# Will this change to a Trainium2 kernel pass its check?

The kernel runs 4 model parts in a row (deberta, fastc, griffin, zamba) on the 8 cores of one Trainium2 chip. It is written with Tile and Bass and kept as a source tree under src/, which a build step joins into one file. The check builds it, runs it in the instruction-level simulator with the race detector on, and compares the outputs with a reference. The source before the change passes.

## The change

~~~diff
--- /dev/null
+++ b/src/common/early.py
@@ -0,0 +1,3 @@
+def writes(engine, *tensors):
+    engine.clobber_nop([engine.lower_ap(t[:]) for t in tensors])
+
--- a/src/common/sems.py
+++ b/src/common/sems.py
@@ -1,10 +1,11 @@
 from types import SimpleNamespace
 COUNTS = {"pe": 6, "act": 5, "dve": 7, "pool": 4}
-NORM = {"tallied": "dve", "rooted": "pool", "shifted": "dve", "centred_d": "dve", "centred_a": "act", "flipped": "pe", "fed_d": "dve", "fed_a": "act"}
+NORM = {"tallied": ("dve", 3), "rooted": ("pool", 0), "shifted": ("dve", 4), "centred_d": ("dve", 5), "centred_a": ("act", 3),
+        "flipped": ("pe", 5), "fed_d": ("dve", 6), "fed_a": ("act", 4)}
 class Sems:
     def __init__(self, tc):
         for engine, count in COUNTS.items():
             setattr(self, engine, [tc.alloc_semaphore(f"{engine}{i}") for i in range(count)])
-        self.small = [tc.alloc_semaphore(f"small{i}") for i in range(9)]
-        self.norm = SimpleNamespace(**{name: tc.alloc_semaphore(name) for name in NORM})
+        self.small = [tc.alloc_semaphore(f"small{i}") for i in range(7)]
+        self.norm = SimpleNamespace(**{name: getattr(self, engine)[i] for name, (engine, i) in NORM.items()})
 
--- a/src/deberta/attend.py
+++ b/src/deberta/attend.py
@@ -1,5 +1,5 @@
 from concourse import bass, mybir
-from src.common import softmax, stream
+from src.common import early, softmax, stream
 from src.common.arena import P
 from src.common.window import LEFT
 from src.deberta.config import E, KC
@@ -28,6 +28,8 @@
         (filed, 2): [d.v[:], *arena.held(6, 7)],
     }
     with g.tc.tile_critical(name="de_attend", done=done):
+        early.writes(g.nc.scalar, d.p, d.stat, d.pt)
+        early.writes(g.nc.vector, d.stat, d.pt)
         score(g, 0, scored, raised)
         score(g, 1, scored, raised)
         value(g, valued)
--- a/src/deberta/load.py
+++ b/src/deberta/load.py
@@ -34,7 +34,7 @@
     items = [(d.far_b[:], hankel(g, d.far_b, 1, 384 - 384 * odd)), g.c.core()]
     items += [(d.xr[at : at + n, :], w("x")[bass.ds(first, n), :]) for first, n, at in window.pieces(g.c.pid)]
     items += [(d.flat[LANES[i] : LANES[i] + 1, :], w(n)[:].unsqueeze(0)) for n, i in {"b_o": B_O, "b_down": B_DOWN, **WIDE}.items()]
-    stream.bring(g, "de_small", g.sem.small[7], nc.sync, items)
+    stream.bring(g, "de_small", g.sem.small[4], nc.sync, items)
     stream.feed(g, W_O, W_UP + 2)
 def hankel(g, out, row, first):
     far = g.ins["deberta_pos_bias"]
--- a/src/fastc/attend.py
+++ b/src/fastc/attend.py
@@ -1,4 +1,4 @@
-from src.common import clock, softmax, stream
+from src.common import clock, early, softmax, stream
 from src.common.window import OWN, ROWS
 from src.fastc.config import D, E, HEADS, KC, STREAM, piece_of
 from src.fastc.plan import FLAT, W_MID
@@ -23,6 +23,9 @@
         (inverted, HEADS + 1): [f.stat[:], g.c.eye2[:]],
     }
     with g.tc.tile_critical(name="fc_attend", done=done):
+        early.writes(g.nc.scalar, f.p, f.stat)
+        early.writes(g.nc.vector, f.diag, f.stat)
+        early.writes(g.nc.gpsimd, f.diag)
         clock.keep(g, 6, 4)
         score(g, 0, scored, raised)
         for s in range(HEADS + 3):
--- a/src/fastc/half.py
+++ b/src/fastc/half.py
@@ -1,5 +1,5 @@
 from concourse import mybir
-from src.common import clock, ffn, norms, stream
+from src.common import clock, early, ffn, norms, stream
 from src.common.window import ROWS
 from src.fastc.config import D, EPS, EPS2, FC, KC, STREAM
 from src.fastc.plan import COLS, F1_DOWN, F1_UP, F2_DOWN, F2_UP, FLAT
@@ -7,7 +7,10 @@
 HALVES = (slice(0, 256), slice(256, 512))
 def norm(g, n, v, ready, eps, gain, bias, out, warm=7):
     f, s = g.fastc, g.sem.norm
+    early.writes(g.nc.gpsimd, f.mv)
+    early.writes(g.nc.scalar, out)
     norms.moments(g, n, [(v, ready)], f.bn, f.mv, eps)
+    early.writes(g.nc.vector, f.cen, out)
     norms.centre(g, n, [("dve", v[:, half], f.cen[:, half]) for half in HALVES], f.mv)
     clock.keep(g, 6, warm)
     parts = (((0, 1), 4, (s.centred_d, 2 * n + 1), "act"), ((2, 3), 5, (s.centred_d, 2 * n + 2), "dve"))
--- a/src/fastc/load.py
+++ b/src/fastc/load.py
@@ -14,7 +14,7 @@
     items += [(f.flat[LANES[lane] : LANES[lane] + 1, :], w(n)[:].unsqueeze(0)) for n, lane in FLAT.items()]
     for first, n, at in window.pieces(g.c.pid):
         items += [(f.turn[at : at + n, i, :], w(name)[bass.ds(first, n), :]) for i, name in enumerate(("cos", "sin"))]
-    stream.bring(g, "fc_small", g.sem.small[8], g.nc.sync, items)
+    stream.bring(g, "fc_small", g.sem.small[5], g.nc.sync, items)
 def late(g):
     flat = g.deberta.flat
     items = [(flat[LANES[i] : LANES[i] + 1, 0:D], g.ins["fastc_" + n][:].unsqueeze(0)) for n, i in WIDE.items()]
--- a/src/fastc/sends.py
+++ b/src/fastc/sends.py
@@ -4,7 +4,7 @@
     return [*(t[:] for t in g.fastc.kts), *(t[0:OWN, :, :] for t in g.fastc.vs)]
 def keys(g, x):
     f = g.fastc
-    for kind, i in (("k", 0), ("k", 1), ("v", 0), ("k", 2), ("v", 1), ("v", 2)):
+    for kind, i in (("k", 0), ("k", 1), ("k", 2), ("v", 0), ("v", 1), ("v", 2)):
         first, count = PIECES[i]
         src = f.own[i][:] if kind == "k" else f.v[MINE, first * 128 : (first + count) * 128]
         x.gather(i + 3 * (kind == "v"), src, "R p f -> S p R f")
--- a/src/griffin/mlp.py
+++ b/src/griffin/mlp.py
@@ -1,5 +1,5 @@
 from concourse import mybir
-from src.common import clock, stream
+from src.common import clock, early, stream
 from src.common.arena import BF16
 from src.griffin.config import D, HALF, KD, KF, OWN, ROW_PIECES
 from src.griffin.plan import W_DOWN, W_MLP
@@ -14,6 +14,8 @@
         (met, KF): [hid[:], r.act[:], *arena.held(0, 2), *(arena.held(4, 5) if h == 0 else [])],
     }
     with g.tc.tile_critical(name=f"gr_wide{h}", done=done):
+        early.writes(nc.scalar, r.act)
+        early.writes(nc.vector, hid)
         if h == 0:
             clock.keep(g, 6, 14)
             for piece in range(len(ROW_PIECES)):
@@ -43,6 +45,8 @@
         (kept, KD // 2): [part[:], *arena.held(5, 7)],
     }
     with g.tc.tile_critical(name=f"gr_narrow{h}", done=done):
+        early.writes(nc.scalar, part)
+        early.writes(nc.vector, part)
         for j in range(KD):
             out = arena.bank(4 + j % 4)[:, 0:HALF]
             engine, copy, sem = (nc.vector, nc.vector.tensor_copy, kept) if j % 2 else (nc.scalar, nc.scalar.copy, moved)
--- a/src/griffin/recur.py
+++ b/src/griffin/recur.py
@@ -1,5 +1,5 @@
 from concourse import mybir
-from src.common import clock, stream
+from src.common import clock, early, stream
 from src.common.window import OWN
 from src.griffin.config import GROUPS, HALVES, MAIN, SIDE_BY_SIDE, TAIL, TAIL_AT
 from src.griffin.plan import W_U
@@ -25,12 +25,15 @@
         (mixed, 4): [r.gate[:], r.side_own[:], r.tail_side[:], r.mix[:], r.tail_mix[:]],
     }
     with g.tc.tile_critical(name="gr_recur", done=done):
+        early.writes(g.nc.scalar, r.keep, r.gate, r.th, r.feed)
+        early.writes(g.nc.vector, r.keep, r.gate, r.feed, r.mix, r.tail_mix)
         clock.keep(g, 7, 4)
         for piece in range(len(GROUPS)):
             gates(g, piece, made)
         for h in range(2):
             bend(g, h, made, bent, raised)
             shrink(g, h, bent, raised, capped, squared, opened)
+        for h in range(2):
             trail(g, h, squared, opened, rooted, fed, run_, mixed)
 def gates(g, piece, made):
     pe, r, chunks, close = g.nc.tensor, g.griffin, GROUPS[piece], piece == len(GROUPS) - 1
--- a/src/griffin/rows.py
+++ b/src/griffin/rows.py
@@ -1,5 +1,5 @@
 from concourse import bass, mybir
-from src.common import clock, stream
+from src.common import clock, early, stream
 from src.common.arena import BF16
 from src.griffin.config import CHUNKS, CUT, D, EPS, IN, KD, OWN, ROW_PIECES, SIDE_BY_SIDE
 from src.griffin.plan import G_M, W_GATE, W_O
@@ -32,6 +32,8 @@
         (filed, 1): [r.xt[:], *arena.held(2)],
     }
     with g.tc.tile_critical(name="gr_rows", done=done):
+        early.writes(nc.scalar, r.sq2, r.ss)
+        early.writes(nc.vector, r.ss, r.xh)
         add_up(g, outs, w, summed)
         for h in range(2):
             nc.scalar.wait_ge(summed, h + 1)
--- a/src/zamba/enter.py
+++ b/src/zamba/enter.py
@@ -1,5 +1,5 @@
 from concourse import mybir
-from src.common import clock, stream
+from src.common import clock, early, stream
 from src.zamba import links
 from src.zamba.config import BLOCKS, EPS, GET, HEADS, IN, K, PUT, T, TAPS
 from src.zamba.plan import U_COLS, W_U, W_Z
@@ -50,6 +50,8 @@
         (valued, 2 * HEADS): [z.v[:], z.by[:], *arena.held(4, 5)],
     }
     with g.tc.tile_critical(name="za_in", done=done):
+        early.writes(nc.scalar, z.dt, z.u)
+        early.writes(nc.vector, z.root, z.diag, z.scale, z.dt, z.raw, z.gate)
         clock.keep(g, 7, 16)
         for n in range(3):
             make(g, n, slots, made, scaled)
~~~

## Review

The change merges the norm semaphores into engine lists, moves small indices, reorders gathers and adds early writes. Which lines of src use the sem lists, norm and small?

~~~text
$ grep -rnE 'sem\.|sems\.|Sems|small\[|\.norm\b' src
src/main.py:6:from src.common.sems import Sems
src/main.py:22:    g.sem = Sems(tc)
src/griffin/recur.py:12:    made = g.sem.pe[0]
src/griffin/recur.py:13:    bent, raised, rooted = g.sem.act[:3]
src/griffin/recur.py:14:    capped, squared, opened, fed, run_, mixed = g.sem.dve[:6]
src/griffin/mlp.py:9:    made, bent, met = g.sem.pe[0], g.sem.act[0], g.sem.dve[0]
src/griffin/mlp.py:38:    summed, moved, kept = g.sem.pe[1], g.sem.act[1], g.sem.dve[1]
src/griffin/mlp.py:68:    summed, filed = g.sem.pe[0], g.sem.act[0]
src/griffin/mlp.py:81:    turned, written = g.sem.pe[1], g.sem.act[1]
src/griffin/rows.py:12:    summed, turned = g.sem.pe[:2]
src/griffin/rows.py:13:    squared, halved, copied, filed = g.sem.act[:4]
src/griffin/rows.py:14:    added, scaled, kept, gained = g.sem.dve[:4]
src/griffin/rows.py:15:    rooted = g.sem.pool[0]
src/griffin/enter.py:12:    turned, squared, shrunk, gained, rooted = g.sem.pe[0], g.sem.act[0], *g.sem.dve[:2], g.sem.pool[0]
src/griffin/enter.py:39:    made, swept = g.sem.pe[:2]
src/griffin/enter.py:40:    filed, sided = g.sem.act[:2]
src/griffin/enter.py:41:    edged, cut = g.sem.dve[:2]
src/griffin/enter.py:69:    r, copied = g.griffin, g.sem.dve[2]
src/griffin/load.py:24:    stream.bring(g, "gr_small", g.sem.small[2], g.nc.sync, items)
src/griffin/load.py:28:    softened = g.sem.act[0]
src/griffin/load.py:29:    tapped, halved = g.sem.dve[:2]
src/griffin/load.py:46:    dve, r, packed, w = g.nc.vector, g.griffin, g.sem.dve[3], stream.slot(g, W_GATE)
src/deberta/mix.py:10:    summed, picked, s = *g.sem.pe[:2], g.sem.norm
src/deberta/mix.py:11:    spread_a, spread_d = g.sem.act[0], g.sem.dve[0]
src/deberta/project.py:11:    turned, projected = g.sem.pe[:2]
src/deberta/project.py:12:    laid_a, keyed = g.sem.act[:2]
src/deberta/project.py:13:    laid_d, queried, listed, packed_d = g.sem.dve[:4]
src/deberta/project.py:14:    packed = g.sem.pool[0]
src/deberta/ffn.py:10:    pe, s = nc.tensor, g.sem.norm
src/deberta/ffn.py:11:    grouped, summed = g.sem.pe[:2]
src/deberta/ffn.py:12:    lit = g.sem.act[0]
src/deberta/ffn.py:13:    kept, shaped = g.sem.dve[:2]
src/deberta/ffn.py:58:    dve.wait_ge(g.sem.norm.rooted, 1)
src/deberta/attend.py:11:    valued, scored, turned, mixed = g.sem.pe[:4]
src/deberta/attend.py:12:    raised, moved, stored = g.sem.act[:3]
src/deberta/attend.py:13:    peaked, inverted, kept, filed, closed = g.sem.dve[:5]
src/deberta/attend.py:14:    scaled = g.sem.pool[0]
src/deberta/load.py:13:        stream.bring(g, f"de_x{i}", g.sem.small[4 + i], act, [((d.x0, d.x1, d.x2)[i][:], view)])
src/deberta/load.py:20:    out, sem = g.deberta.w_qkv[n], (g.sem.small[2], g.sem.small[3], g.ring.landed[W_QKV])[n]
src/deberta/load.py:28:    stream.bring(g, "de_rows", g.sem.small[0], nc.sync, rows)
(89 lines in all)
~~~

deberta/load.py line 13 uses small[4 + i], which the moved de_small (4) and fc_small (5) now share. What does src/main.py do with the semaphores?

~~~text
$ cat -n src/main.py | sed -n '1,80p'
1	from types import SimpleNamespace
2	from concourse import mybir
3	from src import schedule
4	from src.common import stream
5	from src.common.arena import Arena
6	from src.common.sems import Sems
7	from src.deberta import config as deberta
8	from src.griffin import config as griffin
9	from src.zamba import config as zamba
10	ALL = ("core_a", "core_b", "hbm")
11	PAIR = ("core_a", "core_b")
12	def input_shard_spec():
13	    spec = {}
14	    spec.update(deberta.spec(ALL, PAIR))
15	    spec.update(griffin.spec(ALL, PAIR))
16	    spec.update(zamba.spec(ALL, PAIR))
17	    return spec
18	def tile_stack_deberta_fastc_griffin_zamba_kernel(tc, ins, outs):
19	    nc = tc.nc
20	    arena = Arena(nc)
21	    g = SimpleNamespace(nc=nc, tc=tc, ins=ins, outs=outs, arena=arena)
22	    g.sem = Sems(tc)
23	    g.ring = stream.ring(nc, tc, arena)
24	    order = mybir.EngineType
25	    with tc.manual_schedule(engines={order.SP, order.Activation, order.DVE, order.Pool}):
26	        schedule.run(g)
~~~

The section semantics should be in the docs. Which lines of docs speak of done and clobber_nop?

~~~text
$ grep -rnE 'clobber|done=|tile_critical' docs
(library or docs, not printed)
~~~

Line 3 of src/main.py imports a schedule module. In which order does it run the phases that share the small, norm and engine semaphores?

~~~text
$ cat -n src/schedule.py | sed -n '1,80p'
1	from concourse import mybir
2	from src.common import stream, tables
3	from src.common.arena import BF16, WORK
4	from src.common.consts import Consts
5	from src.common.exchange import Exchange
6	from src.common.window import OWN
7	from src.deberta import attend as de_attend, ffn as de_ffn, load as de_load, mix as de_mix, plan as de_plan, project as de_project, sends as de_sends
8	from src.fastc import attend as fc_attend, close as fc_close, conv as fc_conv, half as fc_half, load as fc_load, plan as fc_plan, project as fc_project, sends as fc_sends
9	from src.griffin import enter as gr_enter, load as gr_load, mlp as gr_mlp, plan as gr_plan, recur as gr_recur, rows as gr_rows, sends as gr_sends
10	from src.zamba import close as za_close, enter as za_enter, load as za_load, mix as za_mix, plan as za_plan, sends as za_sends
11	ACT = mybir.ActivationFunctionType
12	def place(g):
13	    g.loads = de_plan.loads(g.ins) | fc_plan.loads(g.ins) | gr_plan.loads(g.ins)
14	    shift = lambda plan, by: {n: (at + by, *rest) for n, (at, *rest) in plan.items()}
15	    fc_at = max(de_plan.END, za_plan.END)
16	    gr_at = fc_at + fc_plan.END
17	    work = gr_at + gr_plan.END
18	    lay = lambda name, consts, at, plan: g.arena.lay(name, shift(consts, at) | shift(plan, work), WORK)
19	    g.deberta = lay("de", de_plan.CONSTS, 0, de_plan.WORK)
20	    g.fastc = lay("fc", fc_plan.CONSTS, fc_at, fc_plan.WORK)
21	    fc_plan.pieces(g.fastc)
22	    g.griffin = lay("gr", gr_plan.CONSTS, gr_at, gr_plan.WORK)
23	    gr_plan.pieces(g.griffin)
24	    g.zamba = lay("za", za_plan.CONSTS, 0, za_plan.WORK)
25	    za_plan.pieces(g.zamba)
26	    dram = lambda name, shape: g.nc.dram_tensor(name, shape, BF16)
27	    g.y_all = [dram("y0_all", [8, OWN, 768]), dram("y1_all", [8, OWN, 512]), dram("y2_all", [512, 8, 128])]
28	def run(g):
29	    place(g)
30	    g.c = Consts(g.nc, g.arena)
31	    g.c.index()
32	    de_load.first(g)
33	    g.c.made()
34	    g.loads |= za_plan.loads(g.ins, g.c.pid)
35	    de_load.slots(g)
36	    de_load.run(g)
37	    deberta(g)
38	    fastc(g)
39	    griffin(g)
40	    zamba(g)
41	def deberta(g):
42	    de_project.run(g)
43	    g.c.turned()
44	    fc_load.run(g)
45	    with Exchange(g.tc, de_sends.heads_outs(g)) as x:
46	        de_attend.run(g)
47	        de_sends.heads(g, x)
48	    stream.sent(g, 1.0)
49	    g.c.picks()
50	    fc_load.clear(g)
51	    gr_load.clear(g)
52	    tables.fetch(g, ACT.Gelu_apprx_tanh)
53	    de_mix.run(g)
54	    stream.feed(g, 5, 11)
55	    fc_load.prepare(g)
56	    de_ffn.run(g)
57	    stream.feed(g, 12, 14)
58	    gr_load.run(g)
59	    tables.fetch(g, ACT.Silu)
60	def fastc(g):
61	    fc_half.run(g, 1)
62	    tables.fetch(g, ACT.Exp)
63	    fc_load.late(g)
64	    za_load.run(g)
65	    with Exchange(g.tc, fc_sends.keys_outs(g)) as x:
66	        fc_project.run(g)
67	        fc_sends.keys(g, x)
68	    stream.sent(g, 1.5)
69	    fc_attend.run(g)
70	    stream.feed(g, 15, 22)
71	    tables.fetch(g, ACT.Sigmoid)
72	    fc_conv.run(g, (g.griffin.rows, g.griffin.cols, gr_plan.NCOLS))
73	    stream.feed(g, 23, 24)
74	    fc_half.run(g, 2)
75	    stream.feed(g, 25, 27)
76	def griffin(g):
77	    gr_load.prepare(g)
78	    tables.fetch(g, ACT.Gelu_apprx_tanh)
79	    with Exchange(g.tc, gr_sends.u_outs(g) + fc_sends.rows_outs(g)) as x:
80	        fc_close.run(g)
~~~

schedule.py showed the phase order; the docs grep pointed to 02-tile.md lines 118 to 180 for sections with done. When may two sections share a semaphore?

~~~text
$ cat -n docs/trainium-docs/programming-models/02-tile.md | sed -n '116,186p'
(library or docs, not printed)
~~~

The half-step norm of fastc also aliases engine lists. Do fastc/half.py's sections use any handle twice once norm names map to engine lists?

~~~text
$ cat -n src/fastc/half.py | sed -n '1,75p'
1	from concourse import mybir
2	from src.common import clock, ffn, norms, stream
3	from src.common.window import ROWS
4	from src.fastc.config import D, EPS, EPS2, FC, KC, STREAM
5	from src.fastc.plan import COLS, F1_DOWN, F1_UP, F2_DOWN, F2_UP, FLAT
6	ACT = mybir.ActivationFunctionType
7	HALVES = (slice(0, 256), slice(256, 512))
8	def norm(g, n, v, ready, eps, gain, bias, out, warm=7):
9	    f, s = g.fastc, g.sem.norm
10	    norms.moments(g, n, [(v, ready)], f.bn, f.mv, eps)
11	    norms.centre(g, n, [("dve", v[:, half], f.cen[:, half]) for half in HALVES], f.mv)
12	    clock.keep(g, 6, warm)
13	    parts = (((0, 1), 4, (s.centred_d, 2 * n + 1), "act"), ((2, 3), 5, (s.centred_d, 2 * n + 2), "dve"))
14	    norms.flip(g, n, f.cen[:], parts, out, f.cols[:, COLS[gain] : COLS[gain] + KC], f.cols[:, COLS[bias] : COLS[bias] + KC])
15	def norm_done(g, out):
16	    f, s = g.fastc, g.sem.norm
17	    return {
18	        (s.tallied, 3): [f.bn[:]],
19	        (s.rooted, 1): [g.c.root[:]],
20	        (s.centred_d, 2): [f.mv[:]],
21	        (s.flipped, 2): [f.cen[:], g.c.eye[:], g.c.ones[:], *g.arena.held(6)],
22	        (s.fed_a, 2): [out[:], *g.arena.held(4)],
23	        (s.fed_d, 2): [out[:], f.cols[:], *g.arena.held(5)],
24	    }
25	def fed(g):
26	    s = g.sem.norm
27	    return (s.fed_a, 1), (s.fed_a, 2), (s.fed_d, 1), (s.fed_d, 2)
28	def run(g, n):
29	    f, arena, pe = g.fastc, g.arena, g.nc.tensor
30	    grouped, summed = g.sem.pe[:2]
31	    lit = g.sem.act[0]
32	    first_up, first_down = (F1_UP, F1_DOWN) if n == 1 else (F2_UP, F2_DOWN)
33	    w_up, w_down = ([stream.slot(g, at + i) for i in range(2)] for at in (first_up, first_down))
34	    total = arena.bank(STREAM)[0:ROWS, :]
35	    x = g.deberta.y[:, 0:D]
36	    done = norm_done(g, f.ht) | {
37	        (grouped, 2): [w_up[0][:]],
38	        (grouped, 4): [f.ht[:], w_up[1][:]],
39	        (lit, 4): [f.cols[:], *arena.held(0, 2)],
40	        (summed, 1): [*([g.deberta.y[:], g.c.eye2[:]] if n == 1 else []), f.hid[:], f.flat[:], g.c.pick[:], *arena.held(STREAM), *(w[:] for w in w_down)],
41	    }
42	    with g.tc.tile_critical(name=f"fc_half{n}", done=done):
43	        if n == 1:
44	            pe.matmul(total, lhsT=g.c.eye2[0:ROWS, 0:ROWS], rhs=x, start=True, stop=False)
45	        v, eps = (x, EPS) if n == 1 else (total, EPS2)
46	        norm(g, 0, v, None, eps, f"g_f{n}", f"b_f{n}", f.ht, 6 if n == 1 else 7)
47	        up = lambda k, i: w_up[i // 8][:, k * 1024 + i % 8 * 128 : k * 1024 + i % 8 * 128 + 128]
48	        bias = f.cols[:, COLS[f"b_f{n}up"] : COLS[f"b_f{n}up"] + FC]
49	        ffn.rise(g, f.ht, fed(g), up, bias, ACT.Silu, f.hid, (0, 1, 2, 3), {8: first_up}, grouped, lit)
50	        down = lambda i, j: w_down[i // 8][:, i % 8 * D : i % 8 * D + D]
51	        ffn.fall(g, f.hid, [total], down, n == 2, {0: first_up + 1, 8: first_down, 15: first_down + 1}, lit, False)
52	        pe.matmul(total, lhsT=g.c.pick[:, FLAT[f"b_f{n}down"], 0:ROWS], rhs=f.flat[:], start=False, stop=True, skip_group_check=n == 2).then_inc(summed, 1)
~~~

The docs (02-tile.md) say that the values in done= count from the section's entry, so that sections can share a semaphore. Hazard A: recur.py now runs both shrinks before trail; which waits and scratch tiles does that disturb?

~~~text
$ cat -n src/griffin/recur.py | sed -n '9,88p'
9	flat = lambda t: t[:].rearrange("p r t -> p (r t)")
10	def run(g):
11	    r, arena = g.griffin, g.arena
12	    made = g.sem.pe[0]
13	    bent, raised, rooted = g.sem.act[:3]
14	    capped, squared, opened, fed, run_, mixed = g.sem.dve[:6]
15	    done = {
16	        (made, 6): [*(t[:] for t in r.us), r.w_gate[:], r.w_gate_tail[:], r.flat[:], g.c.ones[:], *arena.held(7)],
17	        (bent, 6): [r.half[:], *arena.held(0, 2, 4, 5)],
18	        (raised, 4): [r.th[:], r.decay[:]],
19	        (rooted, 4): [],
20	        (capped, 4): [],
21	        (squared, 4): [],
22	        (opened, 4): [r.u_own[:], r.tail_u[:]],
23	        (fed, 4): [],
24	        (run_, 4): [r.keep[:], r.feed[:]],
25	        (mixed, 4): [r.gate[:], r.side_own[:], r.tail_side[:], r.mix[:], r.tail_mix[:]],
26	    }
27	    with g.tc.tile_critical(name="gr_recur", done=done):
28	        clock.keep(g, 7, 4)
29	        for piece in range(len(GROUPS)):
30	            gates(g, piece, made)
31	        for h in range(2):
32	            bend(g, h, made, bent, raised)
33	            shrink(g, h, bent, raised, capped, squared, opened)
34	            trail(g, h, squared, opened, rooted, fed, run_, mixed)
35	def gates(g, piece, made):
36	    pe, r, chunks, close = g.nc.tensor, g.griffin, GROUPS[piece], piece == len(GROUPS) - 1
37	    us = r.us[piece]
38	    for h in range(2):
39	        for i in range(3):
40	            out = g.arena.bank(3 * h + i)[0 : MAIN if i < 2 else SIDE_BY_SIDE, 0 : 3 * OWN]
41	            for k in chunks:
42	                weights = r.w_gate[:, i, k, :] if i < 2 else r.w_gate_tail[:, k, :]
43	                at = (k - chunks[0]) * OWN
44	                last = pe.matmul(out, lhsT=weights, rhs=us[:, 3 * h : 3 * h + 3, at : at + OWN], start=k == 0, stop=i < 2 and close and k == chunks[-1])
45	                if piece == h == 0 and i == 0:
46	                    stream.free(g, W_U + k, last)
47	                if close and h == i == 0 and k == chunks[0]:
48	                    stream.arrived(g, last)
49	            if close and i == 2:
50	                last = pe.matmul(out, lhsT=r.flat[:, 0:SIDE_BY_SIDE], rhs=g.c.ones[:, 0 : 3 * OWN], start=False, stop=True)
51	            if close:
52	                last.then_inc(made, 1)
53	def bend(g, h, made, bent, raised):
54	    act, r = g.nc.scalar, g.griffin
55	    n = HALVES[h].stop - HALVES[h].start
56	    bank = lambda i: g.arena.bank(3 * h + i)[:, 0:n]
57	    for i, (out, src, bias) in enumerate(((r.keep[BLOCK, 0, HALVES[h]], bank(0)[BLOCK], r.half[BLOCK, 0:1]), (r.gate[BLOCK, 0, HALVES[h]], bank(1)[BLOCK], r.half[BLOCK, 1:2]))):
58	        act.wait_ge(made, 3 * h + i + 1)
59	        act.activation(out, src, ACT.Tanh, scale=0.5, bias=bias).then_inc(bent, 1)
60	    act.wait_ge(made, 3 * h + 3)
61	    act.activation(r.th[:, HALVES[h]], bank(2)[0:SIDE_BY_SIDE], ACT.Tanh, scale=0.5).then_inc(bent, 1)
62	    act.wait_ge(bent, 3 * h + 1)
63	    act.activation(r.keep[BLOCK, 0, HALVES[h]], r.keep[BLOCK, 0, HALVES[h]], ACT.Exp, scale=r.decay[BLOCK, 0:1], bias=r.decay[BLOCK, 0:1]).then_inc(raised, 1)
64	    act.wait_ge(bent, 3 * h + 3)
65	    act.activation(r.keep[TAIL_AT, 1, HALVES[h]], r.th[0:TAIL, HALVES[h]], ACT.Exp, scale=r.decay[0:TAIL, 2:3], bias=r.decay[0:TAIL, 2:3]).then_inc(raised, 1)
66	def shrink(g, h, bent, raised, capped, squared, opened):
67	    dve, r = g.nc.vector, g.griffin
68	    inputs = ((r.gate[BLOCK, 0, HALVES[h]], flat(r.u_own)[BLOCK, HALVES[h]]), (r.th[TAIL_AT, HALVES[h]], flat(r.tail_u)[TAIL_AT, HALVES[h]]))
69	    for i, lanes in enumerate(LANES):
70	        keep = r.keep[lanes, i, HALVES[h]]
71	        dve.wait_ge(raised, 2 * h + i + 1)
72	        dve.tensor_scalar(keep, keep, 1.0, None, ALU.min).then_inc(capped, 1)
73	        gate, u = inputs[i]
74	        dve.wait_ge(bent, 3 * h + 2 + i)
75	        dve.scalar_tensor_tensor(r.gate[lanes, i, HALVES[h]], gate, 1.0, u, ALU.add, ALU.mult).then_inc(opened, 1)
76	        dve.wait_ge(capped, 2 * h + i + 1)
77	        dve.tensor_tensor(r.feed[lanes, i, HALVES[h]], keep, keep, ALU.mult).then_inc(squared, 1)
78	def trail(g, h, squared, opened, rooted, fed, run_, mixed):
79	    act, dve, r = g.nc.scalar, g.nc.vector, g.griffin
80	    for i, lanes in enumerate(LANES):
81	        feed = r.feed[lanes, i, HALVES[h]]
82	        act.wait_ge(squared, 2 * h + i + 1)
83	        act.activation(feed, feed, ACT.Sqrt, scale=-1.0, bias=1.0).then_inc(rooted, 1)
84	    for i, lanes in enumerate(LANES):
85	        n = 2 * h + i
86	        keep, gate, feed = (t[lanes, i, HALVES[h]] for t in (r.keep, r.gate, r.feed))
87	        dve.wait_ge(rooted, n + 1)
88	        dve.wait_ge(opened, n + 1)
~~~

Hazard B: a norm name that a section uses without listing it would now carry an earlier count from an engine list. The section de_mix by the grep takes s = g.sem.norm beside pe[:2], act[0] and dve[0]. Are its norm keys listed?

~~~text
$ cat -n src/deberta/mix.py | sed -n '8,60p'
8	def run(g):
9	    nc, d, arena = g.nc, g.deberta, g.arena
10	    summed, picked, s = *g.sem.pe[:2], g.sem.norm
11	    spread_a, spread_d = g.sem.act[0], g.sem.dve[0]
12	    left, right = sums(g)
13	    done = {
14	        (summed, 2): [d.mixr[:], d.w_o[:], d.flat[:], d.xr[:], g.c.pick[:]],
15	        (picked, 8): [],
16	        (spread_a, 3): [d.wide[:], *arena.held(2, 4)],
17	        (spread_d, 3): [d.wide[:], *arena.held(3, 5, 7)],
18	        (s.tallied, 4): [d.bn[:]],
19	        (s.rooted, 1): [g.c.root[:]],
20	        (s.shifted, 1): [d.mv[:]],
21	        (s.centred_d, 1): arena.held(0),
22	        (s.centred_a, 1): arena.held(0),
23	        (s.flipped, 2): [d.cen[:], g.c.eye[:], g.c.ones[:], *arena.held(6)],
24	        (s.fed_d, 4): [d.x1t[:], d.cols[:], *arena.held(4)],
25	        (s.fed_a, 2): [d.x1t[:], *arena.held(5)],
26	    }
27	    with g.tc.tile_critical(name="de_mix", done=done):
28	        add_up(g, (left, right), summed, picked, spread_a, spread_d)
29	        norms.moments(g, 0, ((left, (summed, 1)), (right, (summed, 2))), d.bn, d.mv, EPS)
30	        norms.centre(g, 0, (("dve", left, d.cen[:, LEFT]), ("act", right, d.cen[:, RIGHT])), d.mv)
31	        clock.keep(g, 6, 7)
32	        parts = ((range(0, 4), 4, (s.centred_d, 1), "dve"), (range(4, 6), 5, (s.centred_a, 1), "act"))
33	        norms.flip(g, 0, d.cen[:], parts, d.x1t, d.cols[:, G_A : G_A + KC], d.cols[:, B_A : B_A + KC])
34	def wide(g, picked, spread_a, spread_d):
35	    d, arena = g.deberta, g.arena
36	    n = [WIDE[v] for v in ("g_a", "b_a", "g_m", "b_m")]
37	    pieces = [(n[0], LEFT, 2, 0), (n[1], LEFT, 3, 0), (n[2], LEFT, 4, 0), (n[3], LEFT, 5, 0)]
38	    pieces += [(n[i], RIGHT, 2 + 5 * (i // 2), i % 2 * 256) for i in range(4)]
39	    bank = lambda b: arena.bank(b)[0:ROWS, :]
40	    both = lambda b: bank(b).rearrange("t (i f) -> t i f", i=2)
41	    out = lambda i: d.wide[0:ROWS, i, LEFT]
42	    spread.rows(g, d.flat, pieces[:4], [("act", bank(2), out(0), 1), ("dve", bank(3), out(1), 2), ("act", bank(4), out(2), 3), ("dve", bank(5), out(3), 4)], picked, spread_a, spread_d)
43	    g.nc.tensor.wait_ge(spread_a, 1)
44	    spread.rows(g, d.flat, pieces[4:], [("act", both(2), d.wide[0:ROWS, 0:2, RIGHT], 6), ("dve", both(7), d.wide[0:ROWS, 2:4, RIGHT], 8)], picked, spread_a, spread_d)
45	def add_up(g, outs, summed, picked, spread_a, spread_d):
46	    pe, d = g.nc.tensor, g.deberta
47	    for out, cols in zip(outs, (LEFT, RIGHT)):
48	        pe.matmul(out, lhsT=g.c.eye[0:ROWS, 0:ROWS], rhs=d.xr[:, cols], start=True, stop=False)
49	    bias = lambda out, cols: pe.matmul(out, lhsT=g.c.pick[:, B_O, 0:ROWS], rhs=d.flat[:, cols], start=False, stop=cols is RIGHT)
50	    bias(outs[0], LEFT)
51	    wide(g, picked, spread_a, spread_d)
52	    clock.keep(g, 6, 22)
53	    pe.wait_ge(spread_a, 3)
54	    pe.wait_ge(spread_d, 3)
55	    for out, cols in zip(outs, (LEFT, RIGHT)):
56	        for r in range(8):
57	            last = pe.matmul(out, lhsT=d.mixr[:, r, :], rhs=d.w_o[:, r * D + cols.start : r * D + cols.stop], start=False, stop=cols is LEFT and r == 7)
58	        if cols is LEFT:
59	            last.then_inc(summed, 1)
60	    stream.free(g, W_O, last)
~~~

Hazard C: keys() now sends k2 ahead of v0. In which order does the section of fastc/project.py produce f.own and f.v, and on which listed counts?

~~~text
$ cat -n src/fastc/project.py | sed -n '10,88p'
10	def run(g):
11	    nc, f, arena = g.nc, g.fastc, g.arena
12	    made, turned, picked = g.sem.pe[:3]
13	    filed, spread_a = g.sem.act[:2]
14	    spun, doubled = g.sem.dve[:2]
15	    total = arena.bank(STREAM)[0:ROWS, :]
16	    w, w_pw2 = stream.slot(g, W_QKV), stream.slot(g, W_PW2)
17	    done = norm_done(g, f.ht) | {
18	        (made, 3): [f.ht[:], w[:], f.flat[:], g.c.pick[:], *arena.held(STREAM)],
19	        (spun, 16): [f.by[:], f.turn[:], *arena.held(0, 2)],
20	        (turned, 4): [f.qk[:], g.c.eye[:]],
21	        (filed, 1): [f.own0[:]],
22	        (filed, 2): [f.own1[:]],
23	        (filed, 3): [f.own2[:], *arena.held(5, 6)],
24	        (filed, 4): [f.v[:]],
25	        (filed, 8): [f.qz[:], *arena.held(0, 1, 3)],
26	        (doubled, 1): [w_pw2[:]],
27	        (picked, 2): [g.deberta.flat[:]],
28	        (spread_a, 2): [f.wide[:], *arena.held(4, 6)],
29	    }
30	    done = {key: held for key, held in done.items() if key != (g.sem.norm.flipped, 2)} | {(g.sem.norm.flipped, 2): [f.cen[:], g.c.ones[:]]}
31	    with g.tc.tile_critical(name="fc_project", done=done):
32	        norm(g, 0, total, None, EPS2, "g_a", "b_a", f.ht)
33	        make(g, K, 0, made, fed(g))
34	        make(g, Q, 2, made, None)
35	        for n, bank in ((K, 0), (Q, 2)):
36	            for half in range(2):
37	                spin(g, n, half, bank, (made, 1 + (n == Q)), spun)
38	        outs = [turn(g, K, half, (6, 5)[half], (spun, 4 * half + 4), turned) for half in range(2)]
39	        for i, (first, count) in enumerate(PIECES):
40	            half = first * 2 // KC
41	            nc.scalar.wait_ge(turned, 1 + half)
42	            src = outs[half][:, first % 2 : first % 2 + count, MINE]
43	            nc.scalar.copy(f.own[i][:].rearrange("p (k t) -> p k t", k=count), src).then_inc(filed, 1)
44	        make(g, V, 1, made, None)
45	        nc.scalar.wait_ge(made, 3)
46	        nc.scalar.copy(f.v[:], arena.bank(1)[0:ROWS, :]).then_inc(filed, 1)
47	        for half in range(2):
48	            out = turn(g, Q, half, (3, 0)[half], (spun, 4 * half + 12), turned)
49	            nc.scalar.wait_ge(turned, 3 + half)
50	            for i in range(2):
51	                lanes = slice(i * 64, i * 64 + 64)
52	                nc.scalar.copy(f.qz[lanes, 4 * half + i : 4 * half + 4 : 2, :], out[lanes, :, :]).then_inc(filed, 1)
53	        nc.vector.tensor_scalar(w_pw2[:, 0 : KC * D], w_pw2[:, 0 : KC * D], 2.0, None, ALU.mult).then_inc(doubled, 1)
54	        pieces = [(i, slice(0, D), bank, 0) for i, bank in zip(WIDE.values(), (4, 6))]
55	        outs = [("act", arena.bank(bank)[0:ROWS, :], f.wide[0:ROWS, i, :], i + 1) for i, bank in enumerate((4, 6))]
56	        nc.tensor.wait_ge(filed, 3)
57	        spread.rows(g, g.deberta.flat, pieces, outs, picked, spread_a, None)
58	        clock.keep(g, 5, 8)
59	def make(g, n, bank, made, waits):
60	    pe, f, w = g.nc.tensor, g.fastc, stream.slot(g, W_QKV)
61	    out = g.arena.bank(bank)[0:ROWS, :]
62	    pe.matmul(out, lhsT=g.c.pick[:, FLAT["b_" + "qkv"[n]], 0:ROWS], rhs=f.flat[:], start=True, stop=False)
63	    for k in range(KC):
64	        if waits:
65	            pe.wait_ge(*waits[k])
66	        last = pe.matmul(out, lhsT=f.ht[:, k, :], rhs=w[:, (n * KC + k) * D : (n * KC + k + 1) * D], start=False, stop=k == KC - 1)
67	        if n == V and k == 0:
68	            stream.free(g, W_QKV, last)
69	    last.then_inc(made, 1)
70	def spin(g, n, half, bank, ready, spun):
71	    dve, f, cols = g.nc.vector, g.fastc, HALVES[half]
72	    both = g.arena.bank(bank)[0:ROWS, cols].rearrange("t (h e) -> t h e", e=32)
73	    dve.wait_ge(*ready)
74	    for i in range(2):
75	        by = f.turn[:, 2 * (n == Q) + i, :].unsqueeze(1).to_broadcast([ROWS, 8, 32])
76	        dve.tensor_tensor(f.by[:, i, cols].rearrange("t (h e) -> t h e", e=32), both, by, ALU.mult).then_inc(spun, 1)
77	    c, s, out = (t.rearrange("t (h s e) -> t h s e", s=2, e=32) for t in (f.by[:, 0, cols], f.by[:, 1, cols], f.qk[:, n, cols]))
78	    dve.wait_ge(spun, 8 * (n == Q) + 4 * half + 2)
79	    dve.tensor_tensor(out[:, :, 0, :], c[:, :, 0, :], s[:, :, 1, :], ALU.subtract).then_inc(spun, 1)
80	    dve.tensor_tensor(out[:, :, 1, :], c[:, :, 1, :], s[:, :, 0, :], ALU.add).then_inc(spun, 1)
81	def turn(g, n, half, bank, ready, turned):
82	    pe, f = g.nc.tensor, g.fastc
83	    out = g.arena.bank(bank, BF16)[:, 0 : KC // 2 * ROWS].rearrange("p (k t) -> p k t", k=KC // 2)
84	    pe.wait_ge(*ready)
85	    for i in range(KC // 2):
86	        k = KC // 2 * half + i
87	        last = pe.transpose(out[:, i, :], f.qk[:, n, k * 128 : (k + 1) * 128], g.c.eye[0:ROWS, 0:ROWS])
88	    last.then_inc(turned, 1)
~~~

Project.py showed own0 to own2 at filed 1 to 3 and f.v at filed 4, so k2 before v0 follows production. Hazard A remains: which tiles and waits does the rest of trail take now that shrink of the second half comes earlier?

~~~text
$ cat -n src/griffin/recur.py | sed -n '84,115p'
84	    for i, lanes in enumerate(LANES):
85	        n = 2 * h + i
86	        keep, gate, feed = (t[lanes, i, HALVES[h]] for t in (r.keep, r.gate, r.feed))
87	        dve.wait_ge(rooted, n + 1)
88	        dve.wait_ge(opened, n + 1)
89	        dve.scalar_tensor_tensor(feed, feed, 0.5, gate, ALU.mult, ALU.mult).then_inc(fed, 1)
90	        dve.wait_ge(fed, n + 1)
91	        first = r.gate[lanes, i, HALVES[0].stop - 1 : HALVES[0].stop] if h else 0.0
92	        if h:
93	            dve.wait_ge(run_, i + 1)
94	        dve.tensor_tensor_scan(gate, keep, feed, first, ALU.mult, ALU.add).then_inc(run_, 1)
95	        dve.wait_ge(run_, n + 1)
96	        side, mix = ((r.side_own, r.mix), (r.tail_side, r.tail_mix))[i]
97	        dve.tensor_tensor(mix[lanes, HALVES[h]], gate, flat(side)[lanes, HALVES[h]], ALU.mult).then_inc(mixed, 1)
~~~

Trail waits on fed before each scan, and for h = 1 also on run_ at i + 1, behind which the carry reads r.gate, so hazard A looks covered. Hazard E: an early write may wait behind a queue that waits for a later section, such as a load with calm. What follows fc_close in the schedule, and which feeds pass calm?

~~~text
$ cat -n src/schedule.py | sed -n '76,130p'
76	def griffin(g):
77	    gr_load.prepare(g)
78	    tables.fetch(g, ACT.Gelu_apprx_tanh)
79	    with Exchange(g.tc, gr_sends.u_outs(g) + fc_sends.rows_outs(g)) as x:
80	        fc_close.run(g)
81	        gr_enter.scale(g)
82	        gr_enter.run(g)
83	        gr_sends.u_pieces(g, x)
84	        gr_enter.split(g)
85	        gr_sends.u_channels(g, x)
86	        fc_sends.rows(g, x, 7)
87	    gr_load.pack(g)
88	    stream.feed(g, 28, 29, 1)
89	    tables.fetch(g, ACT.Exp)
90	    za_load.prepare(g)
91	    gr_rows.residual(g)
92	    with Exchange(g.tc, gr_sends.mix_outs(g)) as x:
93	        gr_recur.run(g)
94	        gr_sends.mix(g, x)
95	    stream.sent(g, 1.5)
96	    stream.feed(g, 30, 30)
97	    za_load.join(g, 28)
98	    za_load.join(g, 29)
99	    with Exchange(g.tc, gr_sends.rows_outs(g)) as x:
100	        gr_rows.run(g)
101	        gr_sends.rows(g, x)
102	    stream.sent(g, 6.0)
103	    tables.fetch(g, ACT.Gelu_apprx_tanh)
104	    stream.feed(g, 31, 31)
105	    za_load.join(g, 30)
106	def zamba(g):
107	    z, sp = g.zamba, g.nc.sync
108	    g.nc.gpsimd.memset(z.raw[:, :, 0:3], 0.0)
109	    with Exchange(g.tc, [*gr_sends.parts_outs(g, 0), *za_sends.enter_outs(g), *gr_sends.parts_outs(g, 1), gr_sends.y2(g, 0), *de_sends.rows_outs(g)]) as x:
110	        gr_mlp.wide(g, 0)
111	        gr_mlp.narrow(g, 0)
112	        gr_sends.parts(g, x, 0, 0)
113	        gr_mlp.wide(g, 1)
114	        gr_mlp.narrow(g, 1)
115	        gr_mlp.add_up(g, 0)
116	        za_sends.features(g, x, 1)
117	        za_enter.squares(g, g.griffin.yt0)
118	        za_sends.squares(g, x, 2, z.sums)
119	        gr_mlp.by_rows(g, 0)
120	        tables.fetch(g, ACT.Softplus)
121	        gr_sends.parts(g, x, 1, 3)
122	        gr_sends.features(g, x, 0, 4)
123	        de_sends.rows(g, x, 5)
124	    za_load.join(g, 31)
125	    stream.sent(g, 9.0)
126	    za_close.residual(g)
127	    stream.feed(g, 32, 33)
128	    store = lambda rows: sp.dma_start(out=g.outs[2][rows, :], in_=g.y_all[2][rows, :, :].rearrange("t r d -> t (r d)"))
129	    store(slice(0, 256))
130	    for i in range(2):
~~~

Loads 28 and 29 wait for calm from PE gates in gr_recur, which lies later. Hazard C: how does gather in src/common/exchange.py take its index and order, and is there a wait per transfer?

~~~text
$ cat -n src/common/exchange.py | sed -n '1,50p'
1	GROUP = [list(range(8))]
2	class Exchange:
3	    def __init__(self, tc, outs):
4	        self.outs, self.context = outs, tc.collective(replica_groups=GROUP, shared_outs=list(outs), sems=len(outs))
5	    def __enter__(self):
6	        self.cc = self.context.__enter__()
7	        return self
8	    def __exit__(self, *error):
9	        return self.context.__exit__(*error)
10	    def scatter(self, i, src, pattern, view=None):
11	        self._send(i, src, view, rearrange=pattern)
12	    def gather(self, i, src, pattern, view=None):
13	        self._send(i, src, view, repeat=pattern)
14	    def _send(self, i, src, view, **pattern):
15	        out = self.outs[i] if view is None else view
16	        inc = self.cc.remote_dma_broadcast_einops(out, src, remote_sem=self.cc.sems[i], **pattern)
17	        self.cc.wait_inc(self.cc.sems[i], inc, acquire=[self.outs[i]])
~~~

Exchange.py lines 15 to 17 give each gather its own semaphore and wait, and keys keeps index and output paired, so hazard C is closed by these lines and project.py lines 21 to 24. No line read makes a hazard fire; the placement of the clobbered tiles against sends in flight and clobber_nop's own definition were not read. Does the changed kernel pass the check?

## Verdict

1. The change lets norm names and two small loads share semaphores, adds clobber nops, moves trail behind both shrinks and sends k2 before v0.
2. Shared counts: by 02-tile.md the values in done= count from the section's entry. de_mix, norm_done and fc_project list the norm names they use. Their own pe, act and dve indices stay below 3 to 5, and none takes pool[0] beside rooted. small[4] and small[5] repeat de_x0 and de_x1, brought earlier.
3. recur.py: act's second bend waits for made and bent, not for trail. Each scan waits for fed at n + 1, and the second half's carry for run_ at i + 1. rooted at n + 1 follows squared, which follows capped. The absolute counts keep their order.
4. keys: project.py files own2 at filed 3 and v at filed 4; Exchange._send pairs each index with its own semaphore and output.
5. Early writes, the heaviest risk: a nop could wait for work that needs its own section. Loads 28 and 29 wait for calm, which PE raises in gates and which the act and dve nops do not precede on PE. In the lines read, recur lists the named tiles. Whether in-flight sends alias clobbered tiles elsewhere stays open, likely harmless because those waits point to earlier work.

Forecast: passes.

## The check

~~~text
tile_stack_deberta_fastc_griffin_zamba.py: 49 modules, 2538 lines
Relative error of output 0 in the simulator: 3.128e-03
Relative error of output 1 in the simulator: 4.646e-03
Relative error of output 2 in the simulator: 7.251e-03
Relative error of output 3 in the simulator: 8.435e-03
1 passed
~~~

## What the pass rests on

The check passed with four outputs within 8.435e-03 relative error. Every norm name shares an engine list entry now, and mix.py lines 11 and 17 take dve[0] for spread_d beside shifted. Does the build or the run object when shifted loses its own entry and falls on dve[0]?

In the version that passed, the norm names of de_mix take entries that de_mix does not use for its own counts. There spread_d is dve[0] and is listed at 3, and shifted is listed at 1. With shifted on dve[0] as well, the body likely adds 3 + 1 = 4 to a semaphore whose largest listed value is 3, and act's wait for shifted at 1 could be met by a spread copy. By 02-tile.md, the compile ends in an error where Tile is able to tot up a body's increments of a listed semaphore and the sum differs from the highest value listed for it.

~~~diff
--- a/src/common/sems.py
+++ b/src/common/sems.py
@@ -1,6 +1,6 @@
 from types import SimpleNamespace
 COUNTS = {"pe": 6, "act": 5, "dve": 7, "pool": 4}
-NORM = {"tallied": ("dve", 3), "rooted": ("pool", 0), "shifted": ("dve", 4), "centred_d": ("dve", 5), "centred_a": ("act", 3),
+NORM = {"tallied": ("dve", 3), "rooted": ("pool", 0), "shifted": ("dve", 0), "centred_d": ("dve", 5), "centred_a": ("act", 3),
         "flipped": ("pe", 5), "fed_d": ("dve", 6), "fed_a": ("act", 4)}
 class Sems:
     def __init__(self, tc):
~~~

Refused at the build: Tile likely reports for de_mix that the body adds 4 to the semaphore dve0 while the largest value listed in done is 3.

~~~text
tile_stack_deberta_fastc_griffin_zamba.py: 49 modules, 2538 lines
E   AssertionError: tile_critical(done=...) (traced at src/deberta/mix.py:27): the body adds 4 to Sem112 (dve0), but done= lists 3
1 failed
~~~

## Why

In src/common/sems.py the change makes the norm names aliases of engine-list entries; shifted becomes dve[4]. In src/deberta/mix.py, de_mix lists spread_d, on dve[0], at 3 and shifted at 1, so the two counts stay apart, and the changed kernel passed. With only shifted moved to dve[0], the build refused de_mix: the body adds 4 to dve0, but done= lists 3. That run bears out the separate entry for this one pair. The runs do not isolate the other norm names, the early writes, the later trail, the new order of gathers, or the reuse of small[4] and small[5].

Read before the verdict: src/main.py:1-80, src/schedule.py:1-80, docs/trainium-docs/programming-models/02-tile.md:116-186, src/fastc/half.py:1-75, src/griffin/recur.py:9-88, src/deberta/mix.py:8-60, src/fastc/project.py:10-88, src/griffin/recur.py:84-115, src/schedule.py:76-130, src/common/exchange.py:1-50.
